# Will this change to a Trainium2 kernel pass its check?

The kernel runs 4 model parts in a row (falcon, t5enc, olmo, t5dec) on the 8 cores of one Trainium2 chip. It is written with Tile and Bass and kept as a source tree under src/, which a build step joins into one file. The check builds it, runs it in the instruction-level simulator with the race detector on, and compares the outputs with a reference. The source before the change passes.

## The change

~~~diff
--- a/src/common/routes.py
+++ b/src/common/routes.py
@@ -44,12 +44,12 @@
     ex.send(lambda rank: far if far and rank > 3 else name, moves, group=group, then=then)
     if last:
         ex.forget(*sets)
-def ping(layer, src, landing, group, dram):
+def ping(layer, src, landing, group, dram, key="ping"):
     ex = layer.ex
-    names = [f"ping{r}" for r in range(1, CORES)]
+    names = [f"{key}{r}" for r in range(1, CORES)]
     moves = lambda rank: [(lanes_to_rank0(rank, True)[:2], src, [(0, landing[:, rank])])] if rank else []
     then = lambda rank: [ex.arrive_on(0, n) for n in names] if rank == 0 else None
-    ex.send(lambda rank: f"ping{max(rank, 1)}", moves, group=group, then=then)
+    ex.send(lambda rank: f"{key}{max(rank, 1)}", moves, group=group, then=then)
     ex.forget(*names)
     return lambda: on_rank0(layer.tc, lambda: [layer.nc.sync.dma_start(out=dram[r], in_=landing[:, r]) for r in range(1, CORES)])
 
--- a/src/t5dec/kernel.py
+++ b/src/t5dec/kernel.py
@@ -1,9 +1,9 @@
 from src.common.arena import in_bytes
-from src.common.base import ALU, F32, P, flat
+from src.common.base import ALU, BF16, F32, P, flat
 from src.common.exchange import ROWS, SPREAD
 from src.common.handover import take, take_banks, take_over
 from src.common.psum import idle
-from src.common.routes import rows_to_rank0, store_on_rank0
+from src.common.routes import ping, rows_to_rank0, store_on_rank0
 from src.t5dec.config import (
     C, DOWN_AHEAD, DOWN_BEHIND, KD, KF, N_CORES, RT, T, UNITS_A, UNITS_B, UNITS_C, WARM_MIX2, WARM_U2, WARM_X,
 )
@@ -35,6 +35,8 @@
     for name in ("rows1", "rows2"):
         sb(name, [N_CORES, T], F32)
     sb("outg", [P, N_CORES, C])
+    st.pings = {n: st.sb(f"ping_{n}", [P, 8, 4]) for n in ("mix1", "mix2", "h1")}
+    st.dbg = {n: st.nc.dram_tensor(f"dbgp_{n}", [8, P, 4], BF16) for n in st.pings}
     st.arriving = [st.t[n] for n in ("mix1_all", "u1_all", "rows1", "mix2_all", "u2_all", "rows2", "hid_all")]
     sb("v", [P, RT, C])
     st.nc.vector.memset(sb("onesf", [P, P], F32)[:], 1.0)
@@ -56,7 +58,7 @@
     pick_x_columns(st)
     self_qk(st, "qsT", "wq", 2, act_copy(st))
     x_scales(st, 5)
-    landings = [*st.arriving, *(st.t[f"memT{n}"] for n in range(OWN_TILES, RT)), st.t["outg"]]
+    landings = [*st.pings.values(), *st.arriving, *(st.t[f"memT{n}"] for n in range(OWN_TILES, RT)), st.t["outg"]]
     st.ex.open(SETS, [*(t[:] for t in landings), before.out_all])
     self_qk(st, "ksT", "wk", 3, dve_scaled(st))
     memory_units(st, UNITS_A[0])
@@ -68,6 +70,7 @@
     memory_units(st, UNITS_A[2])
     mix1 = self_mix(st, pT, rq)
     st.ex.gather("mix1", flat(st.t["mix1_all"][:]), flat(mix1[:]), group="mix1", **SPREAD)
+    ping(st, mix1[:, 0, 0:4], st.pings["mix1"], "mix1", st.dbg["mix1"], "pmix1")()
     last_rows()
     memory_units(st, UNITS_B)
     share_tiles(st, range(OWN_TILES))
@@ -90,6 +93,8 @@
     mix2_all, u2_all = st.t["mix2_all"], st.t["u2_all"]
     def send(a, mix2):
         st.ex.gather(f"mix2{a}", flat(mix2_all[:, a]), flat(mix2[:]), **SPREAD)
+        if a == 1:
+            ping(st, mix2[:, 0, 0:4], st.pings["mix2"], "mem", st.dbg["mix2"], "pmix2")()
     cross_attention(st, st.t["u1_all"], st.t["rows1"], lambda order: memory_units(st, order), send)
     st.keep_warm(WARM_MIX2, 3)
     def send_u2(m, u):
@@ -117,6 +122,8 @@
             ffn_matmuls(st, n, u2_all, even + odd)
         hid = ffn_hidden(st, n, rsb)
         st.ex.gather(f"h{n}", part(hid_all, n), hid[:], **SPREAD)
+        if n == 1:
+            ping(st, hid[:, 0:4], st.pings["h1"], "mem", st.dbg["h1"], "ph1")()
     dps = [st.ps(f"dps{h}", h, [P, P]) for h in range(2)]
     for n in range(5):
         down_matmuls(st, n, dps, hid_all)
--- a/src/t5dec/plan.py
+++ b/src/t5dec/plan.py
@@ -29,7 +29,7 @@
 HEAPS = ((30, 32), (137, 139), (54, 56), (183, TOP))
 SETS = Block(
     ["mix1", "u1", "q1", *(f"mem{n}" for n in range(4)), "mix20", "mix21", "u20", "u21", "q2",
-     *(f"h{n}" for n in range(5)), "out0", "out1", "near", "far"],
+     *(f"h{n}" for n in range(5)), "out0", "out1", "near", "far", *(f"p{n}{r}" for r in range(1, 8) for n in ("mix1", "mix2", "h1"))],
     groups=["mix1", "mem"],
 )
 class State(Layer):
~~~

## Review

The change adds three pings to the t5dec kernel, each with a landing tile, a DRAM tensor and seven more semaphores. ping sends two-lane writes from ranks 1 to 7 into landing[:, rank] on rank 0, arrives on rank 0 for seven names, then forgets those names; it relies on ex.send, ex.arrive_on and ex.forget, whose bodies the diff does not hold. This call reads src/common/exchange.py: how are counts, waits and readiness of the receivers arranged there?

~~~text
$ cat -n src/common/exchange.py | sed -n '1,80p'
1	from contextlib import ExitStack
2	from concourse import bass
3	from src.common.base import CORES, ENG, WHOLE_CHIP
4	from src.common.ordering import note_own_send, skip_own_sends, skip_triggers
5	from src.common.routes import address, arms
6	BY_RANK = dict(repeat="R p f -> S p R f")
7	ROWS = dict(repeat="R p f -> S (R p) f")
8	SPREAD = dict(repeat="R (i j) f -> S (R i) (j f)", sizes={"i": 16, "j": 8})
9	class Block:
10	    def __init__(self, sets, groups=(), like=()):
11	        self.sets, self.groups, self.like = list(sets), list(groups), dict(like)
12	        assert len(set(self.sets)) == len(self.sets) and set(self.like) <= set(self.sets)
13	        self.slots = len(self.sets) - len(self.like) + len(self.groups)
14	class Set:
15	    def __init__(self, slot):
16	        self.slot, self.triggers = slot, []
17	        self.forget()
18	    def expect(self, count, into, ranks=range(CORES)):
19	        for rank in ranks:
20	            self.owed[rank] += count
21	            self.into[rank].append(into)
22	    def forget(self):
23	        self.owed, self.into = dict.fromkeys(range(CORES), 0), {r: [] for r in range(CORES)}
24	class Group:
25	    def __init__(self, slot):
26	        self.slot, self.due, self.sources = slot, dict.fromkeys(range(CORES), 0), {r: [] for r in range(CORES)}
27	    def note(self, rank, source, count):
28	        self.due[rank] += count
29	        self.sources[rank].append(source)
30	class Exchange:
31	    def __init__(self, tc):
32	        self.tc, self.nc, self.cc, self._open = tc, tc.nc, None, None
33	    def open(self, block, landings):
34	        assert self._open is None, "the block before is still open"
35	        self._open, landings = ExitStack(), list(landings)
36	        self.cc = self._open.enter_context(
37	            self.tc.collective(replica_groups=WHOLE_CHIP, sems=block.slots, shared_outs=landings)
38	        )
39	        free, self._sets = iter(self.cc.sems), {}
40	        for name in block.sets:
41	            shared = name in block.like
42	            self._sets[name] = Set(self._sets[block.like[name]].slot if shared else next(free))
43	        self._groups = {name: Group(next(free)) for name in block.groups}
44	    def close(self):
45	        for name in self._groups:
46	            self.settle(name)
47	        owing = [name for name, one in self._sets.items() if any(one.owed.values())]
48	        assert not owing, f"nobody awaits {owing}"
49	        self._open.close()
50	        self._open = None
51	    def broadcast(self, name, dst, src, *, group=None, **pattern):
52	        one, group = self._sets[name], group and self._groups[group]
53	        one.expect(self.cc.remote_dma_broadcast_einops(
54	            dst, src, remote_sem=one.slot, local_sem=group.slot if group else None, **pattern
55	        ), dst)
56	        one.triggers.append(self.cc.last_trigger.ins)
57	        note_own_send(self.tc, self.cc.last_trigger.ins)
58	        if group:
59	            for rank in range(CORES):
60	                group.note(rank, src, self.nc.gpsimd.remote_dma_broadcast_local_sem_inc)
61	    def arrive(self, name, into=None, hold=False):
62	        one = self._sets[name]
63	        owed, landed = set(one.owed.values()), one.into[0]
64	        assert len(owed) == 1, f"{name} brings the cores different counts: {one.owed}"
65	        one.forget()
66	        return self.cc.wait_inc(one.slot, *owed, acquire=landed if into is None else into, block_collective=hold)
67	    def arrive_on(self, rank, *names):
68	        for one in (self._sets[name] for name in names):
69	            self.cc.wait_inc(one.slot, one.owed[rank], acquire=one.into[rank])
70	    def forget(self, *names):
71	        for name in names:
72	            self._sets[name].forget()
73	    def gather(self, name, dst, src, **how):
74	        self.broadcast(name, dst, src, **how)
75	        return self.arrive(name)
76	    def skip_own(self, name, inst):
77	        skip_triggers(self.tc, inst.ins, self._sets[name].triggers)
78	    def send(self, name, moves, *, group=None, then=None, apart=False):
79	        group, plans = group and self._groups[group], {rank: moves(rank) for rank in range(CORES)}
80	        set_of = lambda rank: self._sets[name(rank) if callable(name) else name]
~~~

The diff enlarges SETS in src/t5dec/plan.py by twenty-one names and leaves HEAPS unchanged. This call reads that plan: where are tiles placed, and are the new ping tiles named in it?

~~~text
$ cat -n src/t5dec/plan.py | sed -n '1,80p'
1	from src.common.arena import Turns, places
2	from src.common.base import BF16, F32, P
3	from src.common.exchange import Block
4	from src.common.handover import Step, load_step, take
5	from src.common.layer import Layer
6	from src.common.ordering import skip_own_sends
7	from src.common.plan import TOP
8	from src.common.psum import accumulate, product
9	from src.common.stream import BUSY, FREE, Load, by_partition
10	from src.t5dec.config import C, D, FL, KD
11	PLACES = places({
12	    "wq": 92, "wk": 100, "wck": 108, "mem0": 116, "g_a_row": 132,
13	    "wcq": 0, "wv": 56, "wcv": 64, "wo": 72, "kT": 80,
14	    **{f"mem{n}": 163 + 4 * n for n in range(1, 4)},
15	    "g_c_row": 179, "g_m_row": 179.5,
16	    **{f"memT{n}": at for n, at in enumerate((139, 143, 147, 151, 155, 159, 84, 88))},
17	    "hT": 16, "squares": 20,
18	    "wco": 8,
19	    "mix1_all": 116, "u1_all": 46, "mix2_all": 50, "u2_all": 26, "outg": 132, "rows1": 136, "rows2": 136.5,
20	    "hid_all": 36,
21	    "wg0": 92, "wu0": 97, "wg1": 102, "wu1": 56,
22	    "wg2": 163, "wu2": 168, "wg3": 173, "wu3": 178,
23	    **{f"wd{n}": at for n, at in enumerate((16, 18.5, 21, 23.5, 72, 74.5, 84, 86.5))},
24	    "cs_p0": 108, "cs_p1": 110, "cs_p2": 112, "cs_p3": 114,
25	    "cs_junk": 77, "cs_pT0": 116, "cs_pT1": 118, "cs_pT2": 2, "cs_pT3": 4,
26	    **{f"{name}{n}": 147 + 0.5 * (3 * n + i) for n in range(5) for i, name in enumerate(("gs", "gl", "us"))},
27	})
28	EARLY_HEAP = (32, 36)
29	HEAPS = ((30, 32), (137, 139), (54, 56), (183, TOP))
30	SETS = Block(
31	    ["mix1", "u1", "q1", *(f"mem{n}" for n in range(4)), "mix20", "mix21", "u20", "u21", "q2",
32	     *(f"h{n}" for n in range(5)), "out0", "out1", "near", "far"],
33	    groups=["mix1", "mem"],
34	)
35	class State(Layer):
36	    def __init__(self, program):
37	        super().__init__(program, "t5dec", 3, PLACES)
38	        self.use_banks((1, 4), (0,), dve=0)
39	        self.lent = False
40	        self.projected = {}
41	    def use_banks(self, transposes, units, dve):
42	        self.mem_banks, self.unit_bank, self.mem_dve = transposes, Turns(units).next, dve
43	    def once(self, name, shape, dtype=BF16):
44	        return self.t[name] if name in self.t else self.sb(name, shape, dtype)
45	    def ps(self, name, index, shape, dtype=F32):
46	        return self.bank(index, shape, dtype, name)
47	    def sums(self, out, pairs, **how):
48	        return accumulate(self.nc, out, pairs, each=lambda inst: skip_own_sends(self.tc, inst.ins), **how)
49	    def product(self, out, w, x, ks=None, **how):
50	        return product(self.nc, out, w, x, ks, each=lambda inst: skip_own_sends(self.tc, inst.ins), **how)
51	def square(st, name):
52	    t = st.sb(name, [P, KD, C])
53	    return [Load(t[:], by_partition(st.ins[f"{name[0]}_{name[1:]}"]), desc=BUSY)]
54	def row(st, name, n):
55	    t = st.sb(f"{name}_row", [1, n])
56	    return [Load(t[:], st.ins[name].rearrange("(o c) -> o c", o=1))]
57	def mem(st, n):
58	    t = st.sb(f"mem{n}", [P, D])
59	    return [Load(t[:], st.ins["mem"][P * n : P * n + P, :], desc=BUSY)]
60	def ffn(st, n, desc=BUSY):
61	    loads = []
62	    for name, src in (("wg", "w_gate"), ("wu", "w_up")):
63	        t = st.sb(f"{name}{n}", [P, 4, FL])
64	        loads.append(Load(t[:], by_partition(st.ins[src], 4 * n, 4 * n + 4), desc=desc))
65	    return loads
66	def down(st, parts):
67	    loads = []
68	    for n in parts:
69	        t = st.sb(f"wd{n}", [P, 5, C])
70	        loads.append(Load(t[:], by_partition(st.ins["w_down"], 5 * n, 5 * n + 5), desc=FREE))
71	    return loads
72	def first_loads(st):
73	    loads = [*mem(st, 0), *square(st, "wck"), *row(st, "g_a", D), *square(st, "wq"), *square(st, "wk")]
74	    for one in loads:
75	        one.desc = FREE
76	    return loads
77	def more_loads(st):
78	    loads = [*square(st, "wv"), *mem(st, 2), *row(st, "g_c", C), *row(st, "g_m", C), *mem(st, 3)]
79	    loads += [*square(st, "wo"), *square(st, "wcv"), *square(st, "wcq")]
80	    for one in loads:
~~~

The diff inserts the pings into src/t5dec/kernel.py after three gathers. This call reads that file: in what order do sends, waits and tile allocations stand around the insertions?

~~~text
$ cat -n src/t5dec/kernel.py | sed -n '1,80p'
1	from src.common.arena import in_bytes
2	from src.common.base import ALU, F32, P, flat
3	from src.common.exchange import ROWS, SPREAD
4	from src.common.handover import take, take_banks, take_over
5	from src.common.psum import idle
6	from src.common.routes import rows_to_rank0, store_on_rank0
7	from src.t5dec.config import (
8	    C, DOWN_AHEAD, DOWN_BEHIND, KD, KF, N_CORES, RT, T, UNITS_A, UNITS_B, UNITS_C, WARM_MIX2, WARM_U2, WARM_X,
9	)
10	from src.t5dec.cross import HALF, cross_attention, half
11	from src.t5dec.ffn import down_matmuls, ffn_banks, ffn_hidden, ffn_matmuls, residual_by_token
12	from src.t5dec.memory import OWN_TILES, memory_tile, memory_units, share_tiles
13	from src.t5dec.plan import EARLY_HEAP, HEAPS, SETS, State, down, early_steps, ffn, square
14	from src.t5dec.project import gained, project_residual, square_sums, token_inv_rms
15	from src.t5dec.self_attention import (
16	    act_copy, broadcast_tokens, dve_scaled, gains, pick_x_columns, self_mix, self_probT, self_qk, self_scores,
17	    self_softmax, self_v, x_scales, x_squares, x_transposed,
18	)
19	def make(program, before):
20	    st = State(program)
21	    return st, early_steps(st, before)
22	def early_units(st, before, order):
23	    if not st.lent:
24	        st.lent = True
25	        take_banks(st, before, (0, 2), (4, 5))
26	    memory_units(st, order)
27	def _tiles(st):
28	    sb = st.sb
29	    for n in range(OWN_TILES, RT):
30	        memory_tile(st, n)
31	    for name in ("mix1_all", "u1_all", "u2_all"):
32	        sb(name, [P, KD, T])
33	    sb("mix2_all", [P, 2, KD, HALF])
34	    sb("hid_all", [P, KF, T])
35	    for name in ("rows1", "rows2"):
36	        sb(name, [N_CORES, T], F32)
37	    sb("outg", [P, N_CORES, C])
38	    st.arriving = [st.t[n] for n in ("mix1_all", "u1_all", "rows1", "mix2_all", "u2_all", "rows2", "hid_all")]
39	    sb("v", [P, RT, C])
40	    st.nc.vector.memset(sb("onesf", [P, P], F32)[:], 1.0)
41	def part(t, n):
42	    return flat(t[:])[:, 1024 * n : 1024 * n + 1024]
43	def start(st, before):
44	    take(st, before, "down")
45	    st.space.heap(*in_bytes(EARLY_HEAP))
46	    st.t["x"] = before.rows[0]
47	    gains(st, "g_a", [P, KD], "o (p k) -> o k p", 0)
48	    idle(st.nc, st.bank(1, [P, 4, P], name="warm")[:], st.const.ident, WARM_X)
49	    x_squares(st)
50	    x_transposed(st, (4, 1))
51	def self_attention(st, before, last_rows, tail):
52	    take_over(st, before, "rows", HEAPS, banks=((2, 4), (5, 8)))
53	    tail("W3 W4 W5")
54	    st.use_banks((6, 7), (1, 0), dve=5)
55	    _tiles(st)
56	    pick_x_columns(st)
57	    self_qk(st, "qsT", "wq", 2, act_copy(st))
58	    x_scales(st, 5)
59	    landings = [*st.arriving, *(st.t[f"memT{n}"] for n in range(OWN_TILES, RT)), st.t["outg"]]
60	    st.ex.open(SETS, [*(t[:] for t in landings), before.out_all])
61	    self_qk(st, "ksT", "wk", 3, dve_scaled(st))
62	    memory_units(st, UNITS_A[0])
63	    scores = self_scores(st)
64	    prob, sums = self_softmax(st, scores)
65	    self_v(st, 0)
66	    memory_units(st, UNITS_A[1])
67	    pT, rq = self_probT(st, prob, sums)
68	    memory_units(st, UNITS_A[2])
69	    mix1 = self_mix(st, pT, rq)
70	    st.ex.gather("mix1", flat(st.t["mix1_all"][:]), flat(mix1[:]), group="mix1", **SPREAD)
71	    last_rows()
72	    memory_units(st, UNITS_B)
73	    share_tiles(st, range(OWN_TILES))
74	    st.ex.settle("mix1")
75	    def send_u1(m, u):
76	        if m == 1:
77	            st.ex.gather("u1", flat(st.t["u1_all"][:]), flat(u[:]), **SPREAD)
78	    x0, g_c, g_m = st.t["xsT"], st.t["g_c"], st.t["g_m"]
79	    x0g = gained(st, "x0g", x0, g_c)
80	    mixed = [(slice(0, T), st.t["mix1_all"])]
~~~

The first part of src/t5dec/kernel.py was printed up to line 80. This call reads the rest: what follows the mix2 and h1 pings, and what ends the kernel?

~~~text
$ cat -n src/t5dec/kernel.py | sed -n '81,150p'
81	    st.x1, sq1 = project_residual(st, "o", "wo", mixed, x0, x0g, g_c, (2, 3), send_u1)
82	    loads = ffn(st, 0) + ffn(st, 1) + square(st, "wco") + ffn(st, 2) + ffn(st, 3) + down(st, DOWN_AHEAD)
83	    st.stream.load(loads, after=st.projected["o"])
84	    memory_units(st, UNITS_C[0])
85	    st.ex.gather("q1", st.t["rows1"][:], square_sums(st, "o", sq1, 4)[:], **ROWS)
86	    st.x1g = gained(st, "x1g", st.x1, g_m)
87	    memory_units(st, UNITS_C[1])
88	    st.ex.settle("mem")
89	def cross(st):
90	    mix2_all, u2_all = st.t["mix2_all"], st.t["u2_all"]
91	    def send(a, mix2):
92	        st.ex.gather(f"mix2{a}", flat(mix2_all[:, a]), flat(mix2[:]), **SPREAD)
93	    cross_attention(st, st.t["u1_all"], st.t["rows1"], lambda order: memory_units(st, order), send)
94	    st.keep_warm(WARM_MIX2, 3)
95	    def send_u2(m, u):
96	        st.ex.gather(f"u2{m}", part(u2_all, m), u[:, m, :], **SPREAD)
97	    halves = [(half(a), mix2_all[:, a, :, :]) for a in range(2)]
98	    x2, sq2 = project_residual(st, "co", "wco", halves, st.x1, st.x1g, st.t["g_m"], (2, 4), send_u2)
99	    st.ex.gather("q2", st.t["rows2"][:], square_sums(st, "co", sq2, 5)[:], **ROWS)
100	    st.x2n = residual_by_token(st, x2, (0, 1))
101	    st.stream.load(down(st, DOWN_BEHIND), after=st.copied)
102	    st.keep_warm(WARM_U2, 3)
103	def feed_forward(st):
104	    nc, u2_all, hid_all = st.nc, st.t["u2_all"], st.t["hid_all"]
105	    ffn_banks(st, (2, 4, 5, 6, 7), last_up=3)
106	    even, odd = list(range(0, KD, 2)), list(range(1, KD, 2))
107	    ffn_matmuls(st, 0, u2_all, even)
108	    ffn_matmuls(st, 1, u2_all, even)
109	    rs3 = token_inv_rms(st, "rs3", st.t["rows2"], 0)
110	    ffn_matmuls(st, 0, u2_all, odd)
111	    rsb = st.sb("rsb3", [P, T], F32)
112	    broadcast_tokens(st, "rsb3_all", rs3, 1, out=rsb[:])
113	    for n in range(5):
114	        if n == 1:
115	            ffn_matmuls(st, n, u2_all, odd)
116	        elif n > 1:
117	            ffn_matmuls(st, n, u2_all, even + odd)
118	        hid = ffn_hidden(st, n, rsb)
119	        st.ex.gather(f"h{n}", part(hid_all, n), hid[:], **SPREAD)
120	    dps = [st.ps(f"dps{h}", h, [P, P]) for h in range(2)]
121	    for n in range(5):
122	        down_matmuls(st, n, dps, hid_all)
123	    seen = [st.t[f"{name}{n}"] for name, parts in (("wg", 4), ("wu", 4), ("wd", 8)) for n in range(parts)]
124	    seen += [*st.arriving[1:], st.t["wcv"], st.t["wco"]]
125	    nc.sync.keepalive_nop([nc.sync.lower_ap(t[:]) for t in seen])
126	    finish(st, dps)
127	def finish(st, dps):
128	    outg = st.t["outg"]
129	    for h in range(2):
130	        cols = slice(P * h, P * h + P)
131	        st.nc.vector.tensor_tensor(out=outg[:, 0, cols], in0=dps[h][:], in1=st.x2n[:, cols], op=ALU.add)
132	    for h in range(2):
133	        cols = slice(P * h, P * h + P)
134	        rows_to_rank0(st.ex, "out0", outg[:, 0, cols], lambda r, cols=cols: outg[:, r, cols], far="out1", last=h == 1)
135	    die = lambda n: flat(outg[:, 4 * n : 4 * n + 4, :])
136	    store_on_rank0(st, [(st.out[:, 1024 * n : 1024 * n + 1024], die(n)) for n in range(2)])
137	    st.ex.close()
~~~

The kernel settles group mem at line 88, before the mix2 and h1 pings, and ends at ex.close, line 137, which settles each group again. This call reads the rest of exchange.py: does settle reset its due counts, and what does send do with src and group?

~~~text
$ cat -n src/common/exchange.py | sed -n '78,140p'
78	    def send(self, name, moves, *, group=None, then=None, apart=False):
79	        group, plans = group and self._groups[group], {rank: moves(rank) for rank in range(CORES)}
80	        set_of = lambda rank: self._sets[name(rank) if callable(name) else name]
81	        for rank, plan in plans.items():
82	            lanes = [engine for engines, _, _ in plan for engine in engines]
83	            assert len(set(lanes)) == len(lanes), (rank, lanes)
84	            for engines, src, to in plan:
85	                for dst_rank, landing in to:
86	                    set_of(rank).expect(len(engines), landing, [dst_rank])
87	                if group:
88	                    group.note(rank, src, len(engines))
89	        for arm, rank in arms(self.tc, [ENG.Pool]):
90	            sem, fused = set_of(rank).slot.sem, []
91	            for engines, src, to in plans[rank]:
92	                found = [(landing, *address(arm, dst_rank, engines)) for dst_rank, landing in to]
93	                into = [bass.Dst(landing, rid=rid, pnc=pnc, write_sem=sem) for landing, rid, pnc, _ in found]
94	                fused.append(bass.RemoteDMATransfer(dma_engine_mask=found[0][3], srcs=[src], dsts=into))
95	            if fused:
96	                sent = self.cc.remote_dma_fused(fused, local_sem=group.slot if group else None)
97	                if apart:
98	                    skip_own_sends(self.tc, sent.ins, "it shares no bytes with the broadcasts before it")
99	            if then:
100	                then(rank)
101	    def settle(self, name):
102	        group = self._groups[name]
103	        due, group.due = group.due, dict.fromkeys(range(CORES), 0)
104	        if not any(due.values()):
105	            return
106	        sources, group.sources = group.sources, {r: [] for r in range(CORES)}
107	        def wait(count, aps):
108	            return self.cc.wait_inc(group.slot, count, acquire_for_writing=aps, block_collective=True)
109	        if len(set(due.values())) == 1:
110	            every = []
111	            for ap in (ap for r in range(CORES) for ap in sources[r]):
112	                if not any(ap is one for one in every):
113	                    every.append(ap)
114	            return wait(due[0], every)
115	        for _, rank in arms(self.tc, [ENG.Pool]):
116	            if due[rank]:
117	                wait(due[rank], sources[rank])
~~~

PLACES in src/t5dec/plan.py, lines 11-27, names no ping tile, so the three landings fall to a heap if the layer has one. This call reads src/common/arena.py: how does a heap place a tile?

~~~text
$ cat -n src/common/arena.py | sed -n '1,80p'
1	from src.common.base import BF16, F32, KB, row_bytes
2	from src.common.plan import SBUF_KB
3	BANK, BANKS = 2 * KB, 8
4	class Ledger:
5	    def __init__(self, what, size):
6	        self.what, self.size, self.spans = what, size, []
7	    def take(self, who, lo, hi):
8	        assert 0 <= lo < hi <= self.size, f"{who} takes {self.what} {lo}..{hi} of {self.size}"
9	        for a, b, other in self.spans:
10	            assert b <= lo or hi <= a, f"{who} takes {self.what} {lo}..{hi}, of which {other} holds {a}..{b}"
11	        self.spans.append((lo, hi, who))
12	    def drop(self, who, lo, hi):
13	        self.check(who, lo, hi)
14	        kept = []
15	        for a, b, other in self.spans:
16	            if b <= lo or hi <= a:
17	                kept.append((a, b, other))
18	                continue
19	            kept += [(x, y, other) for x, y in ((a, lo), (hi, b)) if x < y]
20	        self.spans = kept
21	    def check(self, who, lo, hi, name="a span"):
22	        at = lo
23	        for a, b, other in sorted(self.spans):
24	            if other == who and a <= at < b:
25	                at = b
26	        assert at >= hi, f"{who} asks for {name} on {self.what} {lo}..{hi} and does not hold {at}..{hi}"
27	class Arena:
28	    def __init__(self, sbuf, psum):
29	        self.sbuf, self.psum = sbuf, psum
30	        self.bytes, self.banks = Ledger("bytes", int(SBUF_KB * KB)), Ledger("banks", BANKS)
31	    def space(self, who, places=()):
32	        return Space(self, who, dict(places))
33	class Space:
34	    def __init__(self, arena, who, places):
35	        self.arena, self.who, self.places = arena, who, places
36	        self.heaps, self.found = [], {}
37	    def take(self, *spans):
38	        for lo, hi in spans:
39	            self.arena.bytes.take(self.who, lo, hi)
40	    def drop(self, *spans):
41	        for lo, hi in spans:
42	            self.arena.bytes.drop(self.who, lo, hi)
43	    def heap(self, *spans):
44	        self.heaps = [list(span) for span in spans]
45	    def more_heap(self, *spans):
46	        self.heaps += [list(span) for span in spans]
47	    def end_heap(self, lo, hi):
48	        self.heaps = [h for h in self.heaps if h[1] <= lo or h[0] >= hi]
49	    def _find(self, name, size):
50	        if name not in self.found:
51	            heap = next((h for h in self.heaps if h[1] - h[0] >= size), None)
52	            assert heap, f"{self.who}: no heap has {size} bytes for {name}, only {self.heaps}"
53	            self.found[name] = (heap[0], size)
54	            heap[0] += size
55	        at, room = self.found[name]
56	        assert size <= room, f"{self.who}: {name} grows from {room} to {size} bytes"
57	        return at
58	    def tile(self, name, shape, dtype=BF16, at=None, plus=0, bufs=1):
59	        size = -(-row_bytes(shape, dtype) // 32) * 32
60	        key = name if at is None else at
61	        offset = self.places[key] + plus if key in self.places else self._find(key, size * bufs)
62	        self.arena.bytes.check(self.who, offset, offset + size * bufs, name)
63	        return self.arena.sbuf.tile(list(shape), dtype, name=name, offset=offset, bufs=bufs)
64	    def several(self, name, n, shape, dtype=BF16, at=None):
65	        key, step = name if at is None else at, row_bytes(shape, dtype)
66	        if key not in self.places:
67	            return [self.tile(f"{name}{i}", shape, dtype) for i in range(n)]
68	        return [self.tile(f"{name}{i}", shape, dtype, key, i * step) for i in range(n)]
69	    def take_banks(self, lo=0, hi=BANKS):
70	        self.arena.banks.take(self.who, lo, hi)
71	    def drop_banks(self, lo=0, hi=BANKS):
72	        self.arena.banks.drop(self.who, lo, hi)
73	    def bank(self, index, shape, dtype=F32, name="bank"):
74	        size = row_bytes(shape, dtype)
75	        self.arena.banks.check(self.who, index, index + -(-size // BANK), name)
76	        return self.arena.psum.tile(list(shape), dtype, name=name, offset=BANK * index)
77	class Turns:
78	    def __init__(self, items):
79	        self.items, self.taken = list(items), 0
80	    def next(self):
~~~

settle, lines 101-117, swaps due for zeros and waits by rank when counts differ; tile, line 61, sends unplaced names to the first heap with room. Open hazards: heap room, slot count, reuse of a source before its group settles, Pool and SP blocking. The sources of the pings are mix1, mix2 and hid, and the h1 ping is settled only at close, line 137 of kernel.py. This call reads src/t5dec/ffn.py: is hid a fresh tile for each n, or does h2 to h4 write the same bytes again?

~~~text
$ cat -n src/t5dec/ffn.py | sed -n '1,80p'
1	from src.common.base import ACTF, ALU, F32, P
2	from src.common.psum import affine
3	from src.t5dec.config import C, KD, T
4	def ffn_banks(st, banks, last_up):
5	    for n, bank in enumerate(banks):
6	        st.t[f"ffps{n}"] = st.ps(f"ffps{n}", bank, [P, 2, T])
7	    st.t["ffup4"] = st.ps("ffup4", last_up, [P, T])
8	def ffn_part(st, n, which):
9	    return st.t["ffup4"][:] if (n, which) == (4, 1) else st.t[f"ffps{n}"][:, which, :]
10	def ffn_matmuls(st, n, u_all, slots):
11	    for which, name in enumerate(("wg", "wu")):
12	        for k in slots:
13	            w = st.t[f"{name}{k // 4}"][:].rearrange("p k (q n) -> p k n q", n=5)
14	            first = k == 0 and (which == 0 or n == 4)
15	            last = k == KD - 1 and (which == 1 or n == 4)
16	            u = u_all[:, 8 * (k % 2) + k // 2, :]
17	            st.sums(ffn_part(st, n, which), [(w[:, k % 4, n, :], u)], start=first, stop=last)
18	def ffn_hidden(st, n, rsb):
19	    nc = st.nc
20	    gs, gl, us = (st.sb(f"{name}{n}", [P, T], F32) for name in ("gs", "gl", "us"))
21	    hid = st.sb(f"hid{n}", [P, T])
22	    nc.vector.tensor_tensor(out=gs[:], in0=ffn_part(st, n, 0), in1=rsb[:], op=ALU.mult)
23	    nc.scalar.activation(out=gl[:], in_=gs[:], func=ACTF.Gelu_apprx_tanh)
24	    up, other = (gl[:], ffn_part(st, n, 1)) if n == 4 else (ffn_part(st, n, 1), gl[:])
25	    nc.vector.tensor_tensor(out=us[:], in0=up, in1=rsb[:], op=ALU.mult)
26	    nc.vector.tensor_tensor(out=hid[:], in0=other, in1=us[:], op=ALU.mult)
27	    return hid
28	def down_matmuls(st, n, ps, hid_all):
29	    order = [(s, h) for s in range(8) for h in range(2)]
30	    if n == 4:
31	        order.sort(key=lambda sh: sh[1])
32	    for s, h in order:
33	        k = 5 * s + n
34	        w = st.t[f"wd{k // 5}"][:, k % 5, P * h : P * h + P]
35	        st.sums(ps[h][:], [(hid_all[:, 8 * n + s, :], w)], start=n == 0 and s == 0, stop=n == 4 and s == 7)
36	def residual_by_token(st, xT, banks):
37	    nc = st.nc
38	    xn = st.sb("x2n", [P, C], F32)
39	    cols = xn[:].rearrange("t (q m) -> t m q", m=2)
40	    for m in range(2):
41	        ps = st.ps(f"x2ps{m}", banks[m], [P, P])
42	        nc.tensor.transpose(ps[:], xT[:, m, :], st.const.identf[:])
43	        st.copied = affine(nc, "dve", cols[:, m, :], ps[:])
44	    return xn
~~~

The heaps of the layer from self_attention on are four spans in plan.py line 29. This call lists each sb, tile, several, once and heap use under src/t5dec: which unplaced tiles compete for the heap bytes with the three 64-byte landings?

~~~text
$ grep -rnE 'sb\(|\.tile\(|several\(|once\(|heap' src/t5dec
src/t5dec/self_attention.py:7:    ms, rs = st.sb(f"{name}_ms", [p, n], F32), st.sb(name, [p, n], F32)
src/t5dec/self_attention.py:11:    out = st.sb(name, [P, n], F32)[:] if out is None else out
src/t5dec/self_attention.py:14:    ssq, junk = st.sb("ssq1", [P, 1], F32), st.sb("squares", [P, D])
src/t5dec/self_attention.py:18:    hT = st.sb("hT", [P, KD, T])
src/t5dec/self_attention.py:27:    affine(st.nc, "dve", st.sb("scale1", [P, 1], F32)[:], rs[:], 0.125)
src/t5dec/self_attention.py:31:    turn_row(st.nc, st.ps(f"{name}_ps", bank, shape), row, st.const.ones[0:1, :], st.sb(name, shape, F32)[:])
src/t5dec/self_attention.py:33:    affine(st.nc, "dve", st.sb("xs", [P, C])[:], st.t["x"][:, st.mine(st.nc.vector, C)])
src/t5dec/self_attention.py:36:    ps, xsT = st.ps("xsps", 5, [P, 2, T], BF16), st.sb("xsT", [P, 2, T])
src/t5dec/self_attention.py:42:    out = st.sb(name, [P, 2, T])
src/t5dec/self_attention.py:47:    affine(st.nc, "act", st.sb("vs", [P, C])[:], ps[:], st.t["rs1"][:])
src/t5dec/self_attention.py:56:    rinv = st.sb(f"{name}_rinv", [P, HL], F32)
src/t5dec/self_attention.py:58:    rb = st.sb(f"{name}_rb", [P, HL, 32], F32)
src/t5dec/self_attention.py:62:    rq = st.sb(f"{name}_rq", [P, T], F32)
src/t5dec/self_attention.py:77:    nm = st.sb("ss_nm", [P, HL], F32)
src/t5dec/self_attention.py:78:    bias = st.sb("ss_bias", [P, HL], F32)
src/t5dec/self_attention.py:79:    sums = st.sb("ss_sum", [P, HL], F32)
src/t5dec/self_attention.py:80:    prob = st.sb("ss_p", [P, HL, P])
src/t5dec/self_attention.py:97:    pT = st.sb("ss_pT", [P, HL, T])
src/t5dec/self_attention.py:107:    mix = st.sb("ss_mix", [P, 2, T])
src/t5dec/cross.py:15:    affine(st.nc, "act", st.sb(f"qcT{a}", [P, 2, HALF])[:], ps[:])
src/t5dec/cross.py:24:        affine(st.nc, "dve", st.sb(name, [P, 2], F32)[:], rs[:], factor)
src/t5dec/cross.py:36:    col, junk = slice(2 * a + par, 2 * a + par + 1), st.once("cs_junk", [P, S])
src/t5dec/cross.py:40:    prob = st.sb(f"cs_p{2 * a + par}", [P, S])
src/t5dec/cross.py:49:    by_both(st.nc, st.sb(f"cs_pT{2 * a + par}", [P, 8, P]), ps, dve)
src/t5dec/cross.py:62:    rinv = st.sb(f"cs_rinv{a}", [P, 2], F32)
src/t5dec/cross.py:63:    mixed = st.sb(f"cs_mixed{a}", [P, 2, HD])
src/t5dec/cross.py:71:    out = st.sb(f"cs_mix{a}", [P, 2, HALF])
src/t5dec/cross.py:76:        st.sb(f"cs_{name}", [P, 4], F32)
src/t5dec/project.py:7:    out = st.sb(name, [P, 2, T], F32)
src/t5dec/project.py:14:    xT = st.sb(f"{name}_x", [P, 2, T], F32)
src/t5dec/project.py:15:    u = st.sb(f"{name}_u", [P, 2, T])
src/t5dec/project.py:16:    sq = st.sb(f"{name}_sq", [P, 2, T])
src/t5dec/project.py:34:    row = st.sb(f"{name}_row", [1, n], F32)
src/t5dec/plan.py:43:    def once(self, name, shape, dtype=BF16):
src/t5dec/plan.py:44:        return self.t[name] if name in self.t else self.sb(name, shape, dtype)
src/t5dec/plan.py:52:    t = st.sb(name, [P, KD, C])
src/t5dec/plan.py:55:    t = st.sb(f"{name}_row", [1, n])
src/t5dec/plan.py:58:    t = st.sb(f"mem{n}", [P, D])
src/t5dec/plan.py:63:        t = st.sb(f"{name}{n}", [P, 4, FL])
src/t5dec/plan.py:69:        t = st.sb(f"wd{n}", [P, 5, C])
(54 lines in all)
~~~

Every hid, cs_mix and ss_mix name is created without reuse in the printed lines. The list was cut at 40 of 54 lines; this call reads the constants of the config: what are C, T, RT, KF and HL?

~~~text
$ grep -rnE = src/t5dec/config.py
3:T = 128
4:D = 2048
5:S = 1024
6:HD = 64
7:HL = 4
8:C = HL * HD
9:FF = 5120
10:FL = FF // N_CORES
11:KD = D // P
12:KF = FF // P
13:RT = S // P
14:EPS = 1e-06
16:    cols = (None, ALL)
33:UNITS_A = ("X", "T2", "*1")
34:UNITS_B = "K2 T3 K3 G V0 V1 V2"
35:UNITS_C = ("V3", "K4 K5 V4 K6 V5 K7")
36:UNITS_X = ("v6 w6", "v7 w7", "", "")
37:WARM_X, WARM_MIX2, WARM_U2 = 4, 13, 7
38:DOWN_AHEAD, DOWN_BEHIND = (0, 1, 2), (3, 4, 5, 6, 7)
~~~

The heap bound TOP comes from src/common/plan.py, imported at line 7 of the t5dec plan. This call reads that file: what is TOP in kilobytes?

~~~text
$ cat -n src/common/plan.py | sed -n '1,60p'
1	SBUF_KB = 207.84375
2	SHARED_KB = (206.53125, SBUF_KB)
3	TOP = SHARED_KB[0]
4	PASSED = {
5	    "falcon.up": (
6	        (0, 32),
7	        (201.875, TOP),
8	    ),
9	    "falcon.down": ((32, 201.875),),
10	    "t5enc.o": (
11	        (28, 32), (56, 64), (84, 92),
12	        (139, 163),
13	        (192, 197),
14	        (201.875, TOP),
15	    ),
16	    "t5enc.g": (
17	        (8, 16), (32, 56),
18	        (64, 84), (163, 183),
19	        (183, 192), (197, 201.875),
20	    ),
21	    "t5enc.down": ((0, 8), (16, 28)),
22	    "t5enc.d": ((92, 120), (132, 139)),
23	    "olmo.tail": ((92, 120), (132, 136)),
24	    "olmo.hidden": (
25	        (0, 8),
26	        (56, 84), (139, 183),
27	    ),
28	    "olmo.down": ((16, 24), (32, 36)),
29	    "olmo.rows": ((8, 16), (24, 32), (36, 56), (84, 92), (136, 139), (183, TOP)),
30	}
~~~

The heaps hold 2 KB, 2 KB, 2 KB and 23.53 KB, and the landings add 3 times 64 bytes at 30 KB; the printed tiles leave room. Settling mix1 now takes the per-rank path. This call looks in lib/concourse: which files define collective, wait_inc and remote_dma_fused?

~~~text
$ grep -rnE 'def (collective|wait_inc|remote_dma_fused|remote_dma_broadcast_einops|SwitchCoreId|alloc_sem\w*)|block_collective|acquire_for_writing' lib/concourse
(library or docs, not printed)
~~~

The grep pointed to tile.py for wait_inc. This call reads lines 700 to 779 of it: what must an announced wait in an arm satisfy?

~~~text
$ cat -n lib/concourse/tile.py | sed -n '700,779p'
(library or docs, not printed)
~~~

Lines 756-759 of tile.py show that arms may announce different totals. SETS rises from 23 to 44 slots, and nothing printed settles a bound on them. It stays open and is weighed in the trace. Does the changed kernel pass the check?

## Verdict

1. The change adds three landings of 8 x 4 BF16 (64 bytes), three pings and 21 slots: SETS goes from 21 sets plus 2 groups (23) to 44.
2. Memory: PLACES has no such names, so arena.py 49-57 places them first in the heap at 30 KB, next to u2_all (26 to 30 KB). The heaps hold 6 KB plus 23.53 KB, and the printed tiles leave room: a likely fit, since a part of the list was cut.
3. Landings: they are made before ex.open and passed as shared_outs, like outg.
4. Sources: ss_mix, cs_mix1 and hid1 have their own names and heap bytes (self_attention.py 107, cross.py 71, ffn.py 21), so later writes do not reach them although the mix2 and h1 pings come after the settling of mem at line 88 and are settled at close; the mix1 ping is settled at line 74.
5. Counts: settle (exchange.py 101-117) resets due, then waits by rank: on ranks 1 to 7 mix1 waits on the broadcast's count plus 2 and mem at close on 2 + 2; rank 0 waits for mix1 on the broadcast's count alone and is skipped for mem at close. Pool executes these waits; tile.py 756-759 permits totals that differ by arm.
6. Order: rank 0 waits for peers whose sends need nothing later from rank 0, so the SP store likely cannot close a cycle.
7. Open, and weighing most: the 44 slots asked of tc.collective (exchange.py 36-38), for which no bound was printed. It is likely 44 or more.

Forecast: passes.

## The check

~~~text
tile_stack_falcon_t5_olmo_t5dec.py: 49 modules, 3446 lines
Relative error of output 0 in the simulator: 4.741e-03
Relative error of output 1 in the simulator: 6.382e-03
Relative error of output 2 in the simulator: 7.222e-03
Relative error of output 3 in the simulator: 8.189e-03
1 passed
~~~

## What the pass rests on

The changed kernel passed, so 44 slots are within the bound. The safety of the three stores rests most on the arrivals announced for rank 0, routes.py line 51. This call asks where tile.py uses its record of raised semaphores and announced waits: is a send without an announcement refused?

~~~text
$ grep -rnE '_waits_announced|_sems_raised|_sems_raising' lib/concourse/tile.py
(library or docs, not printed)
~~~

The src/ tree now holds the changed kernel. This call reads the changed ping in src/common/routes.py: what are the exact lines on which a patch can remove the acquire of the landing for the t5dec keys and leave olmo alone?

~~~text
$ cat -n src/common/routes.py | sed -n '40,54p'
40	def rows_to_rank0(ex, name, own, landing, *, far=None, group=None, quick=False, last=True):
41	    sets = [name, far] if far else [name]
42	    moves = lambda rank: [(lanes_to_rank0(rank, quick), own, [(0, landing(rank))])] if rank else []
43	    then = lambda rank: ex.arrive_on(0, *sets) if last and rank == 0 else None
44	    ex.send(lambda rank: far if far and rank > 3 else name, moves, group=group, then=then)
45	    if last:
46	        ex.forget(*sets)
47	def ping(layer, src, landing, group, dram, key="ping"):
48	    ex = layer.ex
49	    names = [f"{key}{r}" for r in range(1, CORES)]
50	    moves = lambda rank: [(lanes_to_rank0(rank, True)[:2], src, [(0, landing[:, rank])])] if rank else []
51	    then = lambda rank: [ex.arrive_on(0, n) for n in names] if rank == 0 else None
52	    ex.send(lambda rank: f"{key}{max(rank, 1)}", moves, group=group, then=then)
53	    ex.forget(*names)
54	    return lambda: on_rank0(layer.tc, lambda: [layer.nc.sync.dma_start(out=dram[r], in_=landing[:, r]) for r in range(1, CORES)])
~~~

The grep before the verdict pointed to tile.py lines 789 to 806 as the end of wait_inc. This call reads them: does an announced wait with an empty acquire remain legal, and what does it then order?

~~~text
$ cat -n lib/concourse/tile.py | sed -n '780,850p'
(library or docs, not printed)
~~~

tile.py 797-806 passes data_deps_only for an announced wait, and its lines 607-610 say that a dma_start issued on a different queue is kept after a Pool wait bearing the token. This call looks for data_deps_only in lib/concourse: does it exempt the SP store from that order?

~~~text
$ grep -rnE 'data_deps_only|def remote_wait_inc' lib/concourse
(library or docs, not printed)
~~~

The grep pointed to mybir.pyi line 899, bass_core_rust.pyi line 350 and bass.py line 848, without stating the effect on a dma_start. This last look asks what the lines of lib/concourse say of dma_start and issue order tokens: does a non-executing marker hold the SP store?

~~~text
$ grep -rnE '(dma_start|DMA|queue).*(issue.order|Pool wait|marker)|(issue.order.token|Pool wait|marker).*(dma_start|DMA|queue)' lib/concourse
(library or docs, not printed)
~~~

The lines did not show whether a non-executing marker holds a dma_start; tile.py lines 607-610 speak of a Pool wait with the token. The patch therefore removes the announcement itself for the three t5dec pings and leaves olmo alone. Does the SP store on rank 0 then read its landing before the peers' bytes arrive?

ex.arrive_on in the then of ping, routes.py line 51, announces on rank 0 that each peer's two-lane write raises its own slot and acquires landing[:, rank]; the SP store that follows at once reads these bytes and waits through that announcement. Without it for the keys pmix1, pmix2 and ph1, forget still clears the owed counts and close accepts them, but nothing read orders the store behind the arrivals. The store should likely read the landing while it holds no bytes of its own tensor.

~~~diff
--- a/src/common/routes.py
+++ b/src/common/routes.py
@@ -48,7 +48,7 @@
     ex = layer.ex
     names = [f"{key}{r}" for r in range(1, CORES)]
     moves = lambda rank: [(lanes_to_rank0(rank, True)[:2], src, [(0, landing[:, rank])])] if rank else []
-    then = lambda rank: [ex.arrive_on(0, n) for n in names] if rank == 0 else None
+    then = lambda rank: [ex.arrive_on(0, n) for n in names] if rank == 0 and key == "ping" else None
     ex.send(lambda rank: f"{key}{max(rank, 1)}", moves, group=group, then=then)
     ex.forget(*names)
     return lambda: on_rank0(layer.tc, lambda: [layer.nc.sync.dma_start(out=dram[r], in_=landing[:, r]) for r in range(1, CORES)])
~~~

Bad read: the build succeeds, and on worker 1 the dma_start of routes.py line 54, likely first for ping_mix1, reads landing bytes reported as uninitialized or potentially conflicting with another tensor.

~~~text
tile_stack_falcon_t5_olmo_t5dec.py: 49 modules, 3446 lines
E   concourse.bass_interp.WorkerFailure: Worker process crashed during simulation: 1 (exit code 1)
E   Worker 1 raised RuntimeError: Attempt to read data for sbuf tensor ping_mix1_20524 (id: 480) accessed memory that's potentially conflicting with
E     - part1_2_19091 (debug: Some(OpDebugInfo(OpDebugInfoData { op_name: None, tensorizer_id: None, filename: Some("tile_stack_falcon_t5_olmo_t5dec.py"), lineno: Some(118), bass_funcname: Some("common_arena__Space.tile"), kernel_name: Some("test_tile_stack_falcon_t5_olmo_t5dec:timed_kernel"), 
E    [len(self.mem_ids) = 580]
E   caused by RuntimeError: in instruction I-20937: OpDebugInfo(OpDebugInfoData { op_name: None, tensorizer_id: None, filename: Some("tile_stack_falcon_t5_olmo_t5dec.py"), lineno: Some(272), bass_funcname: Some("common_routes__ping.<locals>.<lambda>.<locals>.<lambda>"), kernel_name: Some("test_tile_stack_falcon_t5_olmo_t5dec:timed_kernel"), 
1 failed
~~~

## Why

In src/common/routes.py, ping has rank 0 call arrive_on for each of its seven sets; each call names landing[:, rank] as acquired, and the SP dma_start then reads it. The changed kernel passed with this. With the announcements removed for pmix1, pmix2 and ph1, worker 1 stopped in ping's store: its read of ping_mix1 met bytes potentially conflicting with part1_2. That patch removed all three pings' announcements at once and the run stopped at ping_mix1, so ping_mix2 and ping_h1 are not tested separately. Nor do the runs isolate the 44 slots, the heap placement or the per-rank settling of mix1 and mem. Across these runs, the kernel passed while rank 0 announced the arrivals of every ping it stored, and failed when the t5dec announcements were gone.

Read before the verdict: src/common/exchange.py:1-80, src/t5dec/plan.py:1-80, src/t5dec/kernel.py:1-80, src/t5dec/kernel.py:81-150, src/common/exchange.py:78-140, src/common/arena.py:1-80, src/t5dec/ffn.py:1-80, src/common/plan.py:1-60, lib/concourse/tile.py:700-779.
